# Will this change to a Trainium2 kernel pass its check?

The kernel runs 3 model parts in a row (gptneo, yuan, nllbd) on the 8 cores of one Trainium2 chip. It is written with Tile and Bass and kept as a source tree under src/, which a build step joins into one file. The check builds it, runs it in the instruction-level simulator with the race detector on, and compares the outputs with a reference. The source before the change passes.

## The change

~~~diff
--- a/src/common/arena.py
+++ b/src/common/arena.py
@@ -1,7 +1,7 @@
 from src.common.types import BF, F32
 KB = 1024
 R1, R2, R3, R4, R5, R6, R7, R8 = (k * KB for k in (0, 32, 64, 88, 120, 152, 160, 162))
-TOP = 204 * KB
+TOP = 206 * KB
 REGIONS = {
     "g_w_up": (R1, (16, 1024), BF),
     "g_w_down": (R2, (8, 2048), BF),
@@ -66,6 +66,9 @@
     "n_qT": (R1 + 31 * KB + 256, (128,), BF),
     "n_kT": (R1 + 31 * KB + 512, (128,), BF),
     "n_mix_own": (R1 + 31 * KB + 768, (128,), BF),
+    "n_gb_a": (R8 + 6 * KB, (8, 2, 64), BF),
+    "n_gb_c": (R8 + 15 * KB, (8, 2, 64), BF),
+    "n_gb_m": (R8 + 42 * KB, (8, 2, 64), BF),
     "n_pay": (R4 + 28 * KB, (140,), BF),
     "n_ckT": (R4 + 29 * KB, (384,), BF),
     "n_cv": (R4 + 30 * KB, (3, 128), BF),
--- a/src/nllbd/norm.py
+++ b/src/nllbd/norm.py
@@ -30,7 +30,8 @@
     dve.wait_ge(sem[f"n_pay_{site}"], ARRIVED)
     aggregate(core, got.bitcast(F32)[:, :, 64:70], small[:, 16:18], EPS, small[:, 18:20], "n_stat", 3 * i)
     pe.wait_ge(sem[f"n_pay_{site}"], ARRIVED)
-    dve.wait_ge(sem["n_rowe"], 2 * i + 2)
+    dve.wait_ge(sem["n_rowa"], i + 1)
+    dve.wait_ge(sem["n_rowv"], i + 1)
     for j, (a, b) in enumerate(PIECES[i]):
         at = POSTS[i] + 2 * j
         products.chain(core, u[j][:, : b - a], [(got[:, r, 0:128], w[:, r, a:b]) for r in range(8)]).then_inc(sem["n_u"], 1)
--- a/src/nllbd/plan.py
+++ b/src/nllbd/plan.py
@@ -1,7 +1,7 @@
 from src.common.exchange import ARRIVED
 from src.nllbd.config import SITES
 from src.yuan.plan import NEXT, SOURCES
-SEMS = ["n_rows", "n_rowe", "n_mem", "n_meme", "n_pay", "n_payt", "n_paye", "n_payc", "n_stat", "n_u", "n_post"]
+SEMS = ["n_gb", "n_rows", "n_rowa", "n_rowv", "n_mem", "n_meme", "n_pay", "n_payt", "n_paye", "n_payc", "n_stat", "n_u", "n_post"]
 SEMS += ["n_flip", "n_flipe", "n_sc", "n_max", "n_exp", "n_prob", "n_pt", "n_pte", "n_ptv", "n_mix", "n_mixe", "n_x", "n_xc", "n_xs"]
 SEMS += ["n_ht", "n_hida", "n_hidv", "n_dn", "n_dna", "n_dnv", "n_y2", "n_y2e", "n_clear", "n_y1_left", "n_y2_left"]
 SLOTS = [f"n_pay_{s}" for s in SITES] + ["n_mix_a", "n_mix_c", "n_parts"]
--- a/src/nllbd/prepare.py
+++ b/src/nllbd/prepare.py
@@ -2,24 +2,36 @@
 from src.common.vectors import ROWS, WIDTHS, first
 from src.nllbd.config import BIAS, COL, SITES, WIDTH
 from src.nllbd.plan import W_CQ, W_QKV, W_UP
-VECTORS = [(f"nllbd_g_{s}", f"nllbd_b_{s}") for s in SITES]
-def row(core, i, j):
-    pe, act, mem, sem = core.nc.tensor, core.nc.scalar, core.mem, core.sem
+def columns(core):
+    pool, mem, sem = core.nc.gpsimd, core.mem, core.sem
+    pool.wait_ge(sem["y_qkv"], 2)
+    for s in SITES:
+        for j, v in enumerate("gb"):
+            at = first(ROWS, f"nllbd_{v}_{s}")
+            vec = mem["vec_bf"][:, at : at + 8].unsqueeze(2).to_broadcast([128, 8, 64])
+            pool.tensor_copy(mem[f"n_gb_{s}"][:, :, j, :], vec).then_inc(sem["n_gb"], 1)
+def rows(core, i):
+    pe, act, dve, mem, sem = core.nc.tensor, core.nc.scalar, core.nc.vector, core.mem, core.sem
     site = SITES[i]
     w, ps, cols = mem[("n_w_qkv", "n_w_cq", "n_w_up")[i]], mem["n_rowp"][:, : WIDTH[site]], slice(COL[site], COL[site] + WIDTH[site])
     for load in (range(W_QKV, W_QKV + 3), [W_CQ], [W_UP])[i]:
         pe.wait_ge(sem[RING_NAMES[load % RING]], 16 * (load // RING + 1))
+    pe.wait_ge(sem["n_gb"], 6)
     pe.wait_ge(sem["y_mix"], 2)
-    pe.wait_ge(sem["n_rowe"], 2 * i + j)
+    pe.wait_ge(sem["n_rowa"], i)
+    pe.wait_ge(sem["n_rowv"], i)
     pe.wait_ge(sem["n_meme"], (4, 4, 5)[i])
-    at = first(ROWS, VECTORS[i][j])
+    b = first(WIDTHS, BIAS[site])
     for r in range(8):
-        vec = mem["vec_bf"][:, at + r : at + r + 1].to_broadcast([128, 128])
-        x = pe.matmul(ps, vec, w[:, r, :], start=r == 0, stop=r == 7 and j == 0)
-    if j == 1:
-        b = first(WIDTHS, BIAS[site])
-        x = pe.matmul(ps, mem["ones"][0:1, :], mem["brow"][0:1, b : b + WIDTH[site]], start=False, stop=True)
+        if r == 7:
+            pe.matmul(ps[64:128], mem["ones"][0:1, 0:64], mem["brow"][0:1, b : b + WIDTH[site]], start=False, stop=False)
+        gb = mem[f"n_gb_{site}"][:, r].rearrange("p v c -> p (v c)")
+        x = pe.matmul(ps, gb, w[:, r, :], start=r == 0, stop=r == 7)
     x.then_inc(sem["n_rows"], 1)
-    act.wait_ge(sem["n_rows"], 2 * i + j + 1)
-    act.copy(mem["n_rows"][:, j, cols], ps).then_inc(sem["n_rowe"], 1)
+    for eng, half, j, done in ((act, ps[0:64], 0, "n_rowa"), (dve, ps[64:128], 1, "n_rowv")):
+        eng.wait_ge(sem["n_rows"], i + 1)
+        for to in (slice(0, 64), slice(64, 128)):
+            out = mem["n_rows"][to, j, cols]
+            x = act.copy(out, half) if eng is act else dve.tensor_copy(out, half)
+        x.then_inc(sem[done], 1)
 
--- a/src/nllbd/sources.py
+++ b/src/nllbd/sources.py
@@ -27,7 +27,8 @@
     pe, act, mem, sem = core.nc.tensor, core.nc.scalar, core.mem, core.sem
     pe.wait_ge(sem[RING_NAMES[W_CV % RING]], 16 * (W_CV // RING + 1))
     pe.wait_ge(sem["n_meme"], 4)
-    pe.wait_ge(sem["n_rowe"], 4)
+    pe.wait_ge(sem["n_rowa"], 2)
+    pe.wait_ge(sem["n_rowv"], 2)
     at = first(WIDTHS, "nllbd_b_cv")
     for c in range(3):
         for r in range(8):
--- a/src/schedule.py
+++ b/src/schedule.py
@@ -34,6 +34,7 @@
     project.run(core)
     rotary.turn(core)
     rotary.flip(core)
+    prepare.columns(core)
     for n in range(16, 32):
         scores.cached(core, 0, [2 * n - 32, 2 * n - 31])
         keys.transpose(core, [n])
@@ -52,7 +53,7 @@
     values.run(core, 1, range(3))
     values.close(core, 1)
     values.send(core)
-    prepare.row(core, 0, 0)
+    prepare.rows(core, 0)
     warm.run(core, 3, "warm", core.mem["y_v1"][:, 0, :])
     output.run(core, 0)
     norms.send(core, 0, core.mem["y1_own"][:, 0:128], core.mem["y1_own"][:, 0:128])
@@ -60,13 +61,11 @@
     mem = core.mem
     w = mem["n_w_qkv"].rearrange("p r n -> p (r n)")[:, 0:512]
     stream.issue(core, core.nc.scalar, nllbd.late(core, "a"), nllbd.W_O)
-    prepare.row(core, 0, 1)
     norms.project(core, 0)
     total.clear(core)
     queries.run(core, 0)
     attend.run(core, 0)
-    prepare.row(core, 1, 0)
-    prepare.row(core, 1, 1)
+    prepare.rows(core, 1)
     output.run(core, 1)
     residual.add(core, 0)
     norms.send(core, 1, mem["n_x"], mem["n_x_bf"])
@@ -77,7 +76,7 @@
     output.send(core)
     queries.run(core, 1)
     attend.run(core, 1)
-    prepare.row(core, 2, 0)
+    prepare.rows(core, 2)
     warm.run(core, 1, "warm", w)
     residual.add(core, 1)
     norms.send(core, 2, mem["n_x"], mem["n_x_bf"])
@@ -85,8 +84,7 @@
     exchange.settle(core, "n_y1")
 def finish(core):
     w = core.mem["n_w_qkv"].rearrange("p r n -> p (r n)")[:, 0:512]
-    prepare.row(core, 2, 1)
-    warm.run(core, 3, "warm", w)
+    warm.run(core, 9, "warm", w)
     norms.project(core, 2)
     ffn.run(core)
     warm.run(core, 9, "n_rowp", w)
~~~

## Review

The diff raises TOP to 206 KB and places n_gb_a, n_gb_c and n_gb_m at R8 plus 6, 15 and 42 KB in src/common/arena.py. Which other regions lie on those bytes?

~~~text
$ cat -n src/common/arena.py | sed -n '1,80p'
1	from src.common.types import BF, F32
2	KB = 1024
3	R1, R2, R3, R4, R5, R6, R7, R8 = (k * KB for k in (0, 32, 64, 88, 120, 152, 160, 162))
4	TOP = 204 * KB
5	REGIONS = {
6	    "g_w_up": (R1, (16, 1024), BF),
7	    "g_w_down": (R2, (8, 2048), BF),
8	    "y_k0": (R4, (32, 512), BF),
9	    "y_w_qkv": (R3, (16, 3, 256), BF),
10	    "y_k1": (R1, (32, 512), BF),
11	    "y_v0": (R2, (32, 512), BF),
12	    "y_v1": (R5, (32, 512), BF),
13	    "y_w_o0": (R8 + 26 * KB, (16, 128), BF),
14	    "y_w_o1": (R3, (16, 128), BF),
15	    "n_w_qkv": (R3 + 8 * KB, (8, 384), BF),
16	    **{f"n_w_{n}": (R3 + k * KB, (8, 128), BF) for n, k in (("o", 14), ("ck", 16), ("cv", 18), ("cq", 20), ("co", 22))},
17	    "n_w_up": (R4, (8, 512), BF),
18	    "n_w_down": (R4 + 8 * KB, (4, 1024), BF),
19	    "n_memT": (R4 + 22 * KB, (8, 3, 128), BF),
20	    "y_qx": (R6, (32, 128), BF),
21	    "y_px": (R7, (2, 32, 4, 4), BF),
22	}
23	GPTNEO = {
24	    "g_x": (R8, (2048,), BF),
25	    "g_xn": (R8 + 4 * KB, (2048,), BF),
26	    "g_hT": (R8 + 8 * KB, (16, 128), BF),
27	    "g_hidT": (R8 + 12 * KB, (8, 128), BF),
28	    "g_part": (R8 + 14 * KB, (8, 256), BF),
29	    "g_got": (R8 + 18 * KB, (8, 256), BF),
30	}
31	YUAN = {
32	    "y_y0T": (R8, (16, 128), BF),
33	    "y_t1": (R8 + 4 * KB, (4, 2, 64), F32),
34	    "y_t2": (R8 + 6 * KB, (4, 2, 64), F32),
35	    "y_qkv": (R8 + 8 * KB, (6, 128), BF),
36	    "y_qm": (R8 + 9 * KB + 512, (2, 128), BF),
37	    "y_km": (R8 + 10 * KB, (2, 128), BF),
38	    "y_vT": (R8 + 10 * KB + 512, (2, 128), BF),
39	    "y_diag": (R8 + 11 * KB, (128,), BF),
40	    "y_pv": (R8 + 14 * KB, (2, 128), F32),
41	    "y_s": (R8 + 12 * KB, (132,), F32),
42	    "y_p": (R8 + 12 * KB + 544, (132,), F32),
43	    "y_pb": (R8 + 13 * KB + 128, (128,), BF),
44	    "y_pt": (R8 + 13 * KB + 384, (4, 32), BF),
45	    "y_sq": (R8 + 14 * KB, (2048,), BF),
46	    "y_mix": (R8 + 18 * KB, (8, 2, 128), BF),
47	}
48	NLLBD = {
49	    "n_mem": (R8, (3, 1024), BF),
50	    "n_rows": (R1, (2, 1024), F32),
51	    "n_z": (R1 + 8 * KB, (512,), F32),
52	    "n_out": (R1 + 10 * KB, (512,), BF),
53	    "n_got": (R1 + 11 * KB, (8, 140), BF),
54	    "n_mixes": (R1 + 14 * KB, (8, 128), BF),
55	    "n_p": (R1 + 16 * KB, (2, 384), BF),
56	    "n_pb": (R1 + 19 * KB, (2, 384), BF),
57	    "n_pT": (R1 + 21 * KB, (2, 3, 128), BF),
58	    "n_part": (R1 + 23 * KB, (8, 128), BF),
59	    "n_parts": (R1 + 25 * KB, (8, 128), BF),
60	    "y2": (R1 + 27 * KB, (8, 128), BF),
61	    "n_hidT": (R1 + 29 * KB, (4, 128), BF),
62	    "n_x": (R1 + 30 * KB, (128,), F32),
63	    "n_x_bf": (R1 + 30 * KB + 512, (128,), BF),
64	    "n_x_lo": (R1 + 30 * KB + 768, (128,), BF),
65	    "n_y2_own": (R1 + 31 * KB, (128,), BF),
66	    "n_qT": (R1 + 31 * KB + 256, (128,), BF),
67	    "n_kT": (R1 + 31 * KB + 512, (128,), BF),
68	    "n_mix_own": (R1 + 31 * KB + 768, (128,), BF),
69	    "n_pay": (R4 + 28 * KB, (140,), BF),
70	    "n_ckT": (R4 + 29 * KB, (384,), BF),
71	    "n_cv": (R4 + 30 * KB, (3, 128), BF),
72	}
73	KEPT = {
74	    "y0": (R8 + 22 * KB, (8, 256), BF),
75	    "y1": (R8 + 26 * KB, (8, 256), BF),
76	    "brow": (R8 + 30 * KB, (3072,), BF),
77	    "y0_own": (R8 + 36 * KB, (256,), BF),
78	    "y_mix_own": (R8 + 36 * KB + 512, (2, 128), BF),
79	    "y1_own": (R8 + 37 * KB, (256,), BF),
80	    "y0_res": (R8 + 37 * KB + 512, (2, 128), BF),
~~~

n_gb_a covers R8 plus 6 to 8 KB, where y_t2 and half of g_xn lie; n_gb_c covers R8 plus 15 to 17 KB, inside y_sq and g_part, behind y_pv. What lies at R8 plus 42 KB?

~~~text
$ cat -n src/common/arena.py | sed -n '80,140p'
80	    "y0_res": (R8 + 37 * KB + 512, (2, 128), BF),
81	    "x_own": (R8 + 38 * KB, (256,), BF),
82	    "vrow": (R8 + 38 * KB + 512, (128,), BF),
83	    "mask": (R8 + 38 * KB + 768, (128,), BF),
84	    "ident": (R8 + 39 * KB, (128,), BF),
85	    "ones": (R8 + 39 * KB + 256, (128,), BF),
86	    "cs": (R8 + 39 * KB + 512, (2, 64), BF),
87	    "vec": (R8 + 40 * KB, (96,), F32),
88	    "vec_bf": (R8 + 40 * KB + 384, (96,), BF),
89	    "small": (R8 + 40 * KB + 576, (40,), F32),
90	    "half": (R8 + 40 * KB + 736, (1,), F32),
91	    "gown": (R8 + 40 * KB + 768, (3,), F32),
92	}
93	SBUF = REGIONS | GPTNEO | YUAN | NLLBD | KEPT
94	PSUM = {
95	    "vec_p": (7, (96,), BF),
96	    "cs_p": (7, (128,), F32),
97	    **{f"t{i}": (i, (4, 128), BF) for i in range(4)},
98	    **{f"g_dn{i}": (i, (2, 256), F32) for i in range(4)},
99	    **{f"g_up{i}": (4 + i, (4, 128), F32) for i in range(2)},
100	    "g_y0": (6, (256,), F32),
101	    **{f"y_kt{i}": ((4, 5, 7)[i], (2, 512), BF) for i in range(3)},
102	    "y_qk": (6, (4, 2, 64), F32),
103	    "y_v": (0, (256,), F32),
104	    "y_tp": (1, (6, 128), BF),
105	    "y_sn": (1, (2, 128), F32),
106	    "y_pn": (1, (128,), F32),
107	    **{f"y_sc{i}": (2 + i, (4, 4, 32), F32) for i in range(2)},
108	    **{f"y_mx{i}": ((0, 6)[i], (128,), F32) for i in range(2)},
109	    **{f"y_y1{c}": ((2, 5)[c], (128,), F32) for c in range(2)},
110	    "n_u0": (0, (256,), F32),
111	    "n_u1": (4, (256,), F32),
112	    "n_mx": (0, (128,), F32),
113	    "n_payp": (1, (128,), BF),
114	    "n_qp": (1, (128,), BF),
115	    "n_kp": (5, (128,), BF),
116	    **{f"n_htp{c}": ((1, 5)[c], (2, 128), BF) for c in range(2)},
117	    **{f"n_sc{h}": (2 + h, (384,), F32) for h in range(2)},
118	    **{f"n_dn{h}": (2 + h, (512,), F32) for h in range(2)},
119	    **{f"n_pt{h}": (4 + h, (3, 128), BF) for h in range(2)},
120	    "n_rowp": (6, (512,), F32),
121	    **{f"n_memp{c}": ((4, 5, 7)[c], (8, 128), BF) for c in range(3)},
122	    "n_memk": (5, (384,), F32),
123	    "n_memv": (6, (3, 128), F32),
124	    "n_y": (7, (128,), F32),
125	    "warm": (5, (512,), F32),
126	}
~~~

R8 plus 42 KB starts behind gown, the highest entry, and n_gb_m ends at 206 KB; how TOP is used was not shown. Which lines of src use TOP, the four overlapped tiles y_t2, y_sq, g_part and g_xn, the old n_rowe, or the awaited y_qkv?

~~~text
$ grep -rnE '\bTOP\b|y_t2|y_sq\b|g_part|g_xn\b|n_rowe|"y_qkv"|g_got|y_diag' src
src/gptneo/down.py:6:    w, hidT, part = mem["g_w_down"], mem["g_hidT"], mem["g_part"]
src/gptneo/norm.py:9:    small, xn = mem["small"], mem["g_xn"]
src/gptneo/norm.py:14:    dve.tensor_scalar(xn, mem["g_x"], small[:, 24:25], small[:, 27:28], ALU.subtract, ALU.mult).then_inc(sem["g_xn"], 1)
src/gptneo/norm.py:18:    pe.wait_ge(sem["g_xn"], 1)
src/gptneo/reduce.py:8:    scatter(core, core.mem["g_got"], core.mem["g_part"], "g_parts", "sent")
src/gptneo/reduce.py:16:    pe.wait_ge(sem["g_parts"], ARRIVED)
src/gptneo/reduce.py:17:    products.add(core, acc, [mem["g_got"][:, r] for r in range(8)], stop=True).then_inc(sem["g_y0p"], 1)
src/gptneo/plan.py:2:SEMS = ["g_in", "g_own", "g_norm", "g_xn", "g_tp", "g_hTa", "g_hTv", "g_up", "g_hid", "g_dn", "g_pa", "g_pv", "g_y0p", "g_y0"]
src/gptneo/plan.py:3:SLOTS = ["g_parts", "g_y0_all"]
src/nllbd/norm.py:33:    dve.wait_ge(sem["n_rowe"], 2 * i + 2)
src/nllbd/sources.py:30:    pe.wait_ge(sem["n_rowe"], 4)
src/nllbd/plan.py:4:SEMS = ["n_rows", "n_rowe", "n_mem", "n_meme", "n_pay", "n_payt", "n_paye", "n_payc", "n_stat", "n_u", "n_post"]
src/nllbd/plan.py:16:    return [(core.mem["n_mem"], core.ins["nllbd_mem"][:, :].rearrange("(c p) d -> p c d", p=128), [("y_qkv", 2)]), *w]
src/nllbd/prepare.py:13:    pe.wait_ge(sem["n_rowe"], 2 * i + j)
src/nllbd/prepare.py:24:    act.copy(mem["n_rows"][:, j, cols], ps).then_inc(sem["n_rowe"], 1)
src/common/arena.py:4:TOP = 204 * KB
src/common/arena.py:25:    "g_xn": (R8 + 4 * KB, (2048,), BF),
src/common/arena.py:28:    "g_part": (R8 + 14 * KB, (8, 256), BF),
src/common/arena.py:29:    "g_got": (R8 + 18 * KB, (8, 256), BF),
src/common/arena.py:34:    "y_t2": (R8 + 6 * KB, (4, 2, 64), F32),
src/common/arena.py:35:    "y_qkv": (R8 + 8 * KB, (6, 128), BF),
src/common/arena.py:39:    "y_diag": (R8 + 11 * KB, (128,), BF),
src/common/arena.py:45:    "y_sq": (R8 + 14 * KB, (2048,), BF),
src/common/memory.py:1:from src.common.arena import PSUM, SBUF, TOP
src/common/memory.py:6:        slab = nc.alloc_sbuf_tensor("arena", [128, TOP], U8)
src/common/exchange.py:5:LANDING = ["g_got", "y0", "y_mix", "n_got", "n_mixes", "n_parts"]
src/yuan/values.py:10:        pe.wait_ge(sem["y_qkv"], 2)
src/yuan/project.py:16:    act.activation(mem["y_sq"], y0, ACT.Square, accum_out=small[:, 0:1]).then_inc(sem["y_norm"], 1)
src/yuan/plan.py:3:SEMS = ["y_kt", "y_kta", "y_ktv", "y_norm", "y_tp", "y_hTa", "y_hTv", "y_proj", "y_rot", "y_qkv", "y_q", "y_qm", "y_qe", "y_sn", "y_sc"]
src/yuan/softmax.py:36:    dve.tensor_scalar(mem["y_diag"], mem["ident"], mem["small"][:, 8:9], None, ALU.mult).then_inc(sem["y_dg"], 1)
src/yuan/softmax.py:38:    pe.matmul(mem["y_pn"], mem["ones"], mem["y_diag"], start=True, stop=True).then_inc(sem["y_pn"], 1)
src/yuan/rotary.py:5:    qk, t1, t2, r = mem["y_qk"], mem["y_t1"], mem["y_t2"], mem["small"][:, 2:3]
src/yuan/rotary.py:6:    out = mem["y_qkv"]
src/yuan/rotary.py:18:    dve.tensor_tensor(turned[:, :, 1, :], t1[:, :, 1, :], t2[:, :, 1, :], ALU.add).then_inc(sem["y_qkv"], 1)
src/yuan/rotary.py:21:    act.activation(out[:, 4:6, :].rearrange("p a b -> p (a b)"), mem["y_v"], ACT.Copy, scale=r).then_inc(sem["y_qkv"], 1)
src/yuan/rotary.py:26:    pe.wait_ge(sem["y_qkv"], 2)
src/yuan/rotary.py:29:        i = pe.transpose(tp[:, b, :], mem["y_qkv"][:, b, :], mem["ident"])
~~~

src/common/memory.py:6 allocates the arena with TOP bytes per partition, n_rowe is left nowhere outside the hunks, and src/yuan/rotary.py:18 and 21 increment y_qkv. Do the accesses to y_t2 in rotary.py come before both increments, and which engines make them?

~~~text
$ cat -n src/yuan/rotary.py | sed -n '1,50p'
1	from src.common.types import ACT, ALU
2	def turn(core):
3	    nc, mem, sem = core.nc, core.mem, core.sem
4	    act, dve = nc.scalar, nc.vector
5	    qk, t1, t2, r = mem["y_qk"], mem["y_t1"], mem["y_t2"], mem["small"][:, 2:3]
6	    out = mem["y_qkv"]
7	    turned = out[:, 0:4, :].rearrange("p a (b c) -> p a b c", b=2)
8	    cos = mem["cs"][:, 0:1, :].to_broadcast([128, 8, 64])
9	    sin = mem["cs"][:, 1:2, :].to_broadcast([128, 4, 64])
10	    dve.wait_ge(sem["vec"], 5)
11	    dve.wait_ge(sem["y_norm"], 3)
12	    dve.wait_ge(sem["y_proj"], 1)
13	    dve.scalar_tensor_tensor(t1.rearrange("p a b c -> p (a b) c"), qk.rearrange("p a b c -> p (a b) c"), r, cos, ALU.mult, ALU.mult)
14	    dve.scalar_tensor_tensor(t2[:, :, 0, :], qk[:, :, 1, :], r, sin, ALU.mult, ALU.mult)
15	    dve.scalar_tensor_tensor(t2[:, :, 1, :], qk[:, :, 0, :], r, sin, ALU.mult, ALU.mult).then_inc(sem["y_rot"], 1)
16	    dve.wait_ge(sem["y_rot"], 1)
17	    dve.tensor_tensor(turned[:, :, 0, :], t1[:, :, 0, :], t2[:, :, 0, :], ALU.subtract)
18	    dve.tensor_tensor(turned[:, :, 1, :], t1[:, :, 1, :], t2[:, :, 1, :], ALU.add).then_inc(sem["y_qkv"], 1)
19	    act.wait_ge(sem["y_norm"], 3)
20	    act.wait_ge(sem["y_proj"], 2)
21	    act.activation(out[:, 4:6, :].rearrange("p a b -> p (a b)"), mem["y_v"], ACT.Copy, scale=r).then_inc(sem["y_qkv"], 1)
22	def flip(core):
23	    nc, mem, sem = core.nc, core.mem, core.sem
24	    pe, dve = nc.tensor, nc.vector
25	    tp = mem["y_tp"]
26	    pe.wait_ge(sem["y_qkv"], 2)
27	    pe.wait_ge(sem["y_hTv"], 2)
28	    for b in range(6):
29	        i = pe.transpose(tp[:, b, :], mem["y_qkv"][:, b, :], mem["ident"])
30	    i.then_inc(sem["y_q"], 1)
31	    dve.wait_ge(sem["y_q"], 1)
32	    rearranged(core, 0, "y_qm").then_inc(sem["y_qm"], 1)
33	    expand(core, 0)
34	    rearranged(core, 2, "y_km")
35	    dve.tensor_copy(mem["y_vT"], tp[:, 4:6, :]).then_inc(sem["y_qe"], 1)
36	def rearranged(core, b, name):
37	    rows = core.mem["y_tp"][:, b : b + 2, :].rearrange("p h (s g l) -> p s l h g", s=2, l=2)
38	    for s in range(2):
39	        i = core.nc.vector.tensor_copy(core.mem[name][:, s].rearrange("p (l h g) -> p l h g", l=2, h=2), rows[:, s])
40	    return i
41	def expand(core, s):
42	    dve, mem, sem = core.nc.vector, core.mem, core.sem
43	    qx = mem["y_qx"].rearrange("p g m -> p (g m)")
44	    dve.wait_ge(sem["y_qm"], 1)
45	    if s == 0:
46	        dve.wait_ge(sem["zeros"], 1)
47	    else:
48	        dve.wait_ge(sem["y_sc"], 32)
49	    for i in range(4):
50	        x = dve.tensor_copy(qx[:, 32 * i :: 129][:, 0:32], mem["y_qm"][:, s, 32 * i : 32 * i + 32])
~~~

src/yuan/project.py:16 writes y_sq on the scalar engine and increments y_norm; n_gb_c lies in its bytes. Do the following waits in project.py lead from that write to the y_qkv increments?

~~~text
$ cat -n src/yuan/project.py | sed -n '1,50p'
1	from src.common import flip, products
2	from src.common.exchange import ARRIVED
3	from src.common.norm import root
4	from src.common.stream import RING, RING_NAMES
5	from src.common.types import ACT
6	from src.common.vectors import ROWS, first
7	from src.yuan.config import BLOCKS, EPS, WIDTH
8	from src.yuan.plan import W_QKV
9	def run(core):
10	    nc, mem, sem = core.nc, core.mem, core.sem
11	    pe, act = nc.tensor, nc.scalar
12	    y0, y0T, small, w = mem["y0"].rearrange("p r n -> p (r n)"), mem["y_y0T"], mem["small"], mem["y_w_qkv"]
13	    pe.wait_ge(sem["g_y0_all"], ARRIVED)
14	    flip.blocks(core, y0, y0T, mem["vec"][:, first(ROWS, "yuan_g_a") :][:, 0:16], None, "y_tp", "y_hTa", "y_hTv")
15	    act.wait_ge(sem["g_y0_all"], ARRIVED)
16	    act.activation(mem["y_sq"], y0, ACT.Square, accum_out=small[:, 0:1]).then_inc(sem["y_norm"], 1)
17	    root(core, small[:, 0:1], 1.0 / WIDTH, EPS, small[:, 1:3], "y_norm", 1)
18	    for i in (W_QKV, W_QKV + 1):
19	        pe.wait_ge(sem[RING_NAMES[i % RING]], 16 * (i // RING + 1))
20	    pe.wait_ge(sem["g_y0"], 1)
21	    pe.wait_ge(sem["y_hTa"], 2)
22	    pe.wait_ge(sem["y_hTv"], 2)
23	    qk, v = mem["y_qk"].rearrange("p a b c -> p (a b c)"), mem["y_v"]
24	    products.chain(core, qk, [(y0T[:, k, :], w[:, k, 0:2, :].rearrange("p a n -> p (a n)")) for k in range(BLOCKS)]).then_inc(sem["y_proj"], 1)
25	    i = W_QKV + 2
26	    pe.wait_ge(sem[RING_NAMES[i % RING]], 16 * (i // RING + 1))
27	    products.chain(core, v, [(y0T[:, k, :], w[:, k, 2, :]) for k in range(BLOCKS)]).then_inc(sem["y_proj"], 1)
~~~

y_t2 is used on the vector engine before its y_qkv increment (rotary.py:14-18), y_sq is written before the scalar one (project.py:16, rotary.py:21). Open: vec_bf before the gpsimd copies, queue blocking, the SBUF limit, g_part. Which lines touch gpsimd, vec_bf or the vec semaphore?

~~~text
$ grep -rnE 'gpsimd|vec_bf|"vec"|alloc_|n_rows|n_rowp|mem\["ones"\]|mem\["brow"\]' src
src/gptneo/norm.py:20:        eng.wait_ge(sem["vec"], 3)
src/gptneo/norm.py:21:    gain, bias = (mem["vec"][:, first(ROWS, n) :][:, 0:16] for n in ("gptneo_g_m", "gptneo_b_m"))
src/gptneo/reduce.py:5:    sem, pool = core.sem, core.nc.gpsimd
src/gptneo/reduce.py:11:    pe, dve, pool = nc.tensor, nc.vector, nc.gpsimd
src/gptneo/reduce.py:14:    products.row(core, acc, mem["brow"][0:1, at : at + 256])
src/gptneo/plan.py:15:    pool, mem, sem = core.nc.gpsimd, core.mem, core.sem
src/gptneo/up.py:13:        pe.matmul(mem[f"g_up{m // 4}"][:, m % 4, :], mem["brow"][0:1, at + 128 * m : at + 128 * m + 128], mem["ones"][0:1, :], start=m % 4 == 0, stop=False, skip_group_check=True)
src/nllbd/norm.py:8:    pe, act, dve, pool = nc.tensor, nc.scalar, nc.vector, nc.gpsimd
src/nllbd/norm.py:29:    w, rows = mem[("n_w_qkv", "n_w_cq", "n_w_up")[i]], mem["n_rows"][:, :, COL[site] : COL[site] + WIDTH[site]]
src/nllbd/reduce.py:7:    pe, dve, pool = nc.tensor, nc.vector, nc.gpsimd
src/nllbd/reduce.py:10:    products.row(core, acc, mem["brow"][0:1, at : at + 128])
src/nllbd/reduce.py:23:    pool, mem, sem = core.nc.gpsimd, core.mem, core.sem
src/nllbd/sources.py:23:    pe.matmul(mem["n_memk"], mem["brow"][0:1, at : at + 128], mem["ones"][0:1, 0:1].to_broadcast([1, 384]), start=False, stop=True).then_inc(sem["n_mem"], 1)
src/nllbd/sources.py:35:        x = pe.matmul(mem["n_memv"][:, c, :], mem["ones"][0:1, :], mem["brow"][0:1, at : at + 128], start=False, stop=True, skip_group_check=True)
src/nllbd/plan.py:4:SEMS = ["n_rows", "n_rowe", "n_mem", "n_meme", "n_pay", "n_payt", "n_paye", "n_payc", "n_stat", "n_u", "n_post"]
src/nllbd/ffn.py:7:    pe, act, dve, pool = nc.tensor, nc.scalar, nc.vector, nc.gpsimd
src/nllbd/prepare.py:9:    w, ps, cols = mem[("n_w_qkv", "n_w_cq", "n_w_up")[i]], mem["n_rowp"][:, : WIDTH[site]], slice(COL[site], COL[site] + WIDTH[site])
src/nllbd/prepare.py:17:        vec = mem["vec_bf"][:, at + r : at + r + 1].to_broadcast([128, 128])
src/nllbd/prepare.py:21:        x = pe.matmul(ps, mem["ones"][0:1, :], mem["brow"][0:1, b : b + WIDTH[site]], start=False, stop=True)
src/nllbd/prepare.py:22:    x.then_inc(sem["n_rows"], 1)
src/nllbd/prepare.py:23:    act.wait_ge(sem["n_rows"], 2 * i + j + 1)
src/nllbd/prepare.py:24:    act.copy(mem["n_rows"][:, j, cols], ps).then_inc(sem["n_rowe"], 1)
src/nllbd/attend.py:7:    pe, act, dve, pool = nc.tensor, nc.scalar, nc.vector, nc.gpsimd
src/nllbd/residual.py:12:    products.row(core, acc, mem["brow"][0:1, at : at + 128])
src/schedule.py:21:    pid = core.nc.gpsimd.partition_id()
src/schedule.py:92:    warm.run(core, 9, "n_rowp", w)
src/common/products.py:7:    return core.nc.tensor.matmul(acc, core.mem["ones"][0:1, :], bias, start=True, stop=stop)
src/common/norm.py:3:    dve, pool, s = core.nc.vector, core.nc.gpsimd, core.sem[sem]
src/common/arena.py:50:    "n_rows": (R1, (2, 1024), F32),
src/common/arena.py:87:    "vec": (R8 + 40 * KB, (96,), F32),
src/common/arena.py:88:    "vec_bf": (R8 + 40 * KB + 384, (96,), BF),
src/common/arena.py:120:    "n_rowp": (6, (512,), F32),
src/common/core.py:6:        self.sem = {n: tc.alloc_semaphore(n) for n in names}
src/common/core.py:7:        self.sem |= {n: tc.alloc_semaphore(n, fresh=True) for n in remote}
src/common/consts.py:4:    pool, mem, sem = core.nc.gpsimd, core.mem, core.sem["const"]
src/common/consts.py:7:    pool.memset(mem["ones"], 1.0)
src/common/consts.py:14:    pool, mem, sem = core.nc.gpsimd, core.mem, core.sem
src/common/vectors.py:2:NAMES = ["vrow", "brow", "vec", "gown"]
src/common/vectors.py:18:        act.dma_start(mem["brow"][0:1, at : at + width], src).then_inc(sem["brow"], 16)
src/common/vectors.py:23:    pe.transpose(mem["vec_p"], mem["vrow"][0:96, :], mem["ident"][0:96, 0:96]).then_inc(sem["vec"], 1)
(63 lines in all)
~~~

The hunks of src/schedule.py move prepare calls between others. What stands before and after prepare.columns, each prepare.rows and the last warm.run, in program order?

~~~text
$ cat -n src/schedule.py | sed -n '14,93p'
14	    gptneo.load_input(core)
15	    vectors.load(core)
16	    mem, sync = core.mem, core.nc.sync
17	    stream.issue(core, sync, gptneo.stream(core), gptneo.UP)
18	    stream.issue(core, sync, yuan.stream(core, sync.partition_id(), nllbd.sources(core), nllbd.projections(core)), gptneo.END)
19	    consts.build(core)
20	    norm.run(core)
21	    pid = core.nc.gpsimd.partition_id()
22	    gptneo.own_input(core, pid)
23	    vectors.own_gains(core, pid)
24	    consts.build_late(core)
25	    up.run(core)
26	    vectors.spread_turns(core)
27	    down.run(core)
28	    reduce.send_parts(core)
29	    keys.transpose(core, range(0, 8))
30	    reduce.run(core)
31	    output.residual(core, pid)
32	    keys.transpose(core, range(8, 16))
33	    warm.run(core, 16, "y_sc0", mem["y_k0"][:, 0, :])
34	    project.run(core)
35	    rotary.turn(core)
36	    rotary.flip(core)
37	    for n in range(16, 32):
38	        scores.cached(core, 0, [2 * n - 32, 2 * n - 31])
39	        keys.transpose(core, [n])
40	    scores.new(core)
41	    rotary.expand(core, 1)
42	    softmax.run(core, 0)
43	    scores.cached(core, 1, range(16))
44	    softmax.new_value(core, 0)
45	    sources.flip(core)
46	    scores.cached(core, 1, range(16, 32))
47	    sources.keys(core)
48	    values.run(core, 0, range(2))
49	    softmax.run(core, 1)
50	    values.close(core, 0)
51	    softmax.new_value(core, 1)
52	    values.run(core, 1, range(3))
53	    values.close(core, 1)
54	    values.send(core)
55	    prepare.row(core, 0, 0)
56	    warm.run(core, 3, "warm", core.mem["y_v1"][:, 0, :])
57	    output.run(core, 0)
58	    norms.send(core, 0, core.mem["y1_own"][:, 0:128], core.mem["y1_own"][:, 0:128])
59	def decode(core):
60	    mem = core.mem
61	    w = mem["n_w_qkv"].rearrange("p r n -> p (r n)")[:, 0:512]
62	    stream.issue(core, core.nc.scalar, nllbd.late(core, "a"), nllbd.W_O)
63	    prepare.row(core, 0, 1)
64	    norms.project(core, 0)
65	    total.clear(core)
66	    queries.run(core, 0)
67	    attend.run(core, 0)
68	    prepare.row(core, 1, 0)
69	    prepare.row(core, 1, 1)
70	    output.run(core, 1)
71	    residual.add(core, 0)
72	    norms.send(core, 1, mem["n_x"], mem["n_x_bf"])
73	    residual.keep(core, 0)
74	    stream.issue(core, core.nc.scalar, nllbd.late(core, "c"), nllbd.W_CO)
75	    sources.values(core)
76	    norms.project(core, 1)
77	    output.send(core)
78	    queries.run(core, 1)
79	    attend.run(core, 1)
80	    prepare.row(core, 2, 0)
81	    warm.run(core, 1, "warm", w)
82	    residual.add(core, 1)
83	    norms.send(core, 2, mem["n_x"], mem["n_x_bf"])
84	    residual.keep(core, 1)
85	    exchange.settle(core, "n_y1")
86	def finish(core):
87	    w = core.mem["n_w_qkv"].rearrange("p r n -> p (r n)")[:, 0:512]
88	    prepare.row(core, 2, 1)
89	    warm.run(core, 3, "warm", w)
90	    norms.project(core, 2)
91	    ffn.run(core)
92	    warm.run(core, 9, "n_rowp", w)
93	    total.run(core)
~~~

schedule.py keeps prepare.rows(1) before sources.values and puts prepare.rows(2) before the finish warm. The list was cut, so the writer of vec_bf was not shown. Does lib set an SBUF limit that an arena of 206 KB exceeds?

~~~text
$ grep -rnE 'skip_group_check|tile_position|pending_zero|(192|206|207|208) ?\* ?1024|212992|SBUF_(SIZE|USABLE|BYTES)|usable|accumulation group|sbuf_.*size' lib/concourse
(library or docs, not printed)
~~~

src/common/vectors.py:23 makes vec_p on the tensor engine and increments vec; the lines behind it were not shown. Which engine writes vec_bf, and which count of vec covers that write?

~~~text
$ cat -n src/common/vectors.py | sed -n '1,55p'
1	import concourse.bass as bass
2	NAMES = ["vrow", "brow", "vec", "gown"]
3	ROWS = {"gptneo_g_m": 16, "gptneo_b_m": 16, "yuan_g_a": 16}
4	ROWS |= {f"nllbd_{v}_{s}": 8 for s in "acm" for v in "gb"}
5	WIDTHS = {"gptneo_b_up": 1024, "gptneo_b_down": 256, "yuan_cos": 64, "yuan_sin": 64}
6	WIDTHS |= {f"nllbd_b_{n}": 512 if n == "up" else 128 for n in ("q", "k", "v", "cq", "up", "o", "co", "down", "ck", "cv")}
7	def first(table, name):
8	    names = list(table)
9	    return sum(table[n] for n in names[: names.index(name)])
10	def load(core):
11	    act, mem, ins, sem = core.nc.scalar, core.mem, core.ins, core.sem
12	    for n, rows in ROWS.items():
13	        at = first(ROWS, n)
14	        act.dma_start(mem["vrow"][at : at + rows, :], ins[n][:].rearrange("(r p) -> r p", p=128)).then_inc(sem["vrow"], 16)
15	    for n, width in WIDTHS.items():
16	        at = first(WIDTHS, n)
17	        src = ins[n][:, :] if n.startswith("yuan") else ins[n][:].unsqueeze(0)
18	        act.dma_start(mem["brow"][0:1, at : at + width], src).then_inc(sem["brow"], 16)
19	def turn(core):
20	    pe, dve, mem, sem = core.nc.tensor, core.nc.vector, core.mem, core.sem
21	    pe.wait_ge(sem["const"], 3)
22	    pe.wait_ge(sem["vrow"], 16 * len(ROWS))
23	    pe.transpose(mem["vec_p"], mem["vrow"][0:96, :], mem["ident"][0:96, 0:96]).then_inc(sem["vec"], 1)
24	    dve.wait_ge(sem["vec"], 1)
25	    dve.tensor_copy(mem["vec"], mem["vec_p"]).then_inc(sem["vec"], 1)
26	    dve.tensor_copy(mem["vec_bf"], mem["vec_p"]).then_inc(sem["vec"], 1)
27	def spread_turns(core):
28	    pe, dve, mem, sem = core.nc.tensor, core.nc.vector, core.mem, core.sem
29	    at = first(WIDTHS, "yuan_cos")
30	    pe.wait_ge(sem["brow"], 16 * len(WIDTHS))
31	    pe.wait_ge(sem["vec"], 3)
32	    pe.matmul(mem["cs_p"], mem["ones"][0:1, :], mem["brow"][0:1, at : at + 128], start=True, stop=True).then_inc(sem["vec"], 1)
33	    dve.wait_ge(sem["vec"], 4)
34	    dve.tensor_copy(mem["cs"].rearrange("p a b -> p (a b)"), mem["cs_p"]).then_inc(sem["vec"], 1)
35	def own_gains(core, pid):
36	    pool, mem, sem = core.nc.gpsimd, core.mem, core.sem
37	    pool.wait_ge(sem["vec"], 3)
38	    for i, s in enumerate("acm"):
39	        x = pool.tensor_copy(mem["gown"][:, i : i + 1], mem["vec"][:, bass.ds(pid + first(ROWS, f"nllbd_g_{s}"), 1)])
40	    x.then_inc(sem["gown"], 1)
~~~

vec_bf is written at vectors.py:26 and own_gains waits vec 3 on gpsimd, ahead of columns. The lib list pointed to sbuf_usable_end in isa_rust.pyi:40 and bass_core_rust.pyi:1026. Which number do docs give for the usable SBUF, and which rule for matmul groups over partitions?

~~~text
$ grep -rnE 'sbuf_usable_end|[Uu]sable|20[0-9](\.[0-9]+)? ?Ki?B|192 ?Ki?B|group.{0,60}(start|partition|pending|bank)|(start|stop)=.{0,60}(group|partition|bank)|base partition|PSUM.*partition (offset|32|64)' docs
(library or docs, not printed)
~~~

The docs (memories/01-sbuf.md:288) give about 207.87 KiB usable, above 206; by memories/02-psum.md:169 the group check accepts a start=False matmul inside an open group if all that it adds onto was written by that group and it does not add into some elements while overwriting others. Open: whether the vector engine, now waiting in prepare.rows, blocks a weight load. Which semaphores does nllbd/plan.py make each load wait for?

~~~text
$ cat -n src/nllbd/plan.py | sed -n '1,50p'
1	from src.common.exchange import ARRIVED
2	from src.nllbd.config import SITES
3	from src.yuan.plan import NEXT, SOURCES
4	SEMS = ["n_rows", "n_rowe", "n_mem", "n_meme", "n_pay", "n_payt", "n_paye", "n_payc", "n_stat", "n_u", "n_post"]
5	SEMS += ["n_flip", "n_flipe", "n_sc", "n_max", "n_exp", "n_prob", "n_pt", "n_pte", "n_ptv", "n_mix", "n_mixe", "n_x", "n_xc", "n_xs"]
6	SEMS += ["n_ht", "n_hida", "n_hidv", "n_dn", "n_dna", "n_dnv", "n_y2", "n_y2e", "n_clear", "n_y1_left", "n_y2_left"]
7	SLOTS = [f"n_pay_{s}" for s in SITES] + ["n_mix_a", "n_mix_c", "n_parts"]
8	REMOTE = ["n_y1_first", "n_y2_first"]
9	MEM, W_CK, W_CV = (SOURCES + i for i in range(3))
10	W_QKV, W_CQ = NEXT, NEXT + 4
11	W_O, W_UP, W_CO, W_DOWN = (NEXT + i for i in (5, 6, 7, 8))
12	def rows(core, n):
13	    return core.ins["nllbd_w_" + n][:, :].rearrange("(r p) n -> p r n", p=128)
14	def sources(core):
15	    w = [(core.mem["n_w_" + n], core.ins["nllbd_w_" + n][:, :].rearrange("(p r) n -> p r n", p=128), [("y_proj", 2)]) for n in ("ck", "cv")]
16	    return [(core.mem["n_mem"], core.ins["nllbd_mem"][:, :].rearrange("(c p) d -> p c d", p=128), [("y_qkv", 2)]), *w]
17	def projections(core):
18	    w = core.mem["n_w_qkv"]
19	    loads = [(w[:, :, 128 * i : 128 * i + 128], rows(core, n), []) for i, n in enumerate("qkv")]
20	    return loads + [(core.mem["n_w_cq"], rows(core, "cq"), [("y_mixes", ARRIVED)])]
21	def late(core, site):
22	    return [(core.mem["n_w_" + n], rows(core, n), [(f"n_pay_{site}", ARRIVED)]) for n in {"a": ("o", "up"), "c": ("co", "down")}[site]]
~~~

The hunk in nllbd/norm.py puts two waits in front of the vector reads of n_rows. Which engine reads rows in this file, and do the send and project parts hold vector work that the earlier wait on n_rows could block?

~~~text
$ cat -n src/nllbd/norm.py | sed -n '1,60p'
1	from src.common import products
2	from src.common.exchange import ARRIVED, gather
3	from src.common.norm import aggregate
4	from src.common.types import ACT, ALU, F32
5	from src.nllbd.config import BEFORE, COL, EPS, PIECES, POSTS, SITES, US, WIDTH
6	def send(core, i, x, x_bf):
7	    nc, mem, sem = core.nc, core.mem, core.sem
8	    pe, act, dve, pool = nc.tensor, nc.scalar, nc.vector, nc.gpsimd
9	    pay = mem["n_pay"]
10	    for eng in (pe, dve):
11	        eng.wait_ge(*((sem["y_y1"], 1) if i == 0 else (sem["n_xc"], 2 * i - (eng is pe))))
12	    for eng in (act, dve):
13	        eng.wait_ge(sem["sent"], 16 * BEFORE[i])
14	    pe.transpose(mem["n_payp"], x_bf, mem["ident"]).then_inc(sem["n_payt"], 1)
15	    act.wait_ge(sem["gown"], 1)
16	    act.wait_ge(sem["n_payt"], i + 1)
17	    act.activation(pay[:, 0:128], mem["n_payp"], ACT.Copy, scale=mem["gown"][:, i : i + 1]).then_inc(sem["n_paye"], 1)
18	    dve.bn_stats(pay.bitcast(F32)[:, 64:70], x).then_inc(sem["n_pay"], 1)
19	    pool.wait_ge(sem["n_paye"], i + 1)
20	    pool.wait_ge(sem["n_pay"], i + 1)
21	    if i == 1:
22	        pool.wait_ge(sem["n_clear"], 2)
23	    gather(core, mem["n_got"].bitcast(F32), pay.bitcast(F32), f"n_pay_{SITES[i]}", "sent")
24	def project(core, i):
25	    nc, mem, sem = core.nc, core.mem, core.sem
26	    pe, dve = nc.tensor, nc.vector
27	    site = SITES[i]
28	    got, small, u, z = mem["n_got"], mem["small"], (mem["n_u0"], mem["n_u1"]), mem["n_z"]
29	    w, rows = mem[("n_w_qkv", "n_w_cq", "n_w_up")[i]], mem["n_rows"][:, :, COL[site] : COL[site] + WIDTH[site]]
30	    dve.wait_ge(sem[f"n_pay_{site}"], ARRIVED)
31	    aggregate(core, got.bitcast(F32)[:, :, 64:70], small[:, 16:18], EPS, small[:, 18:20], "n_stat", 3 * i)
32	    pe.wait_ge(sem[f"n_pay_{site}"], ARRIVED)
33	    dve.wait_ge(sem["n_rowe"], 2 * i + 2)
34	    for j, (a, b) in enumerate(PIECES[i]):
35	        at = POSTS[i] + 2 * j
36	        products.chain(core, u[j][:, : b - a], [(got[:, r, 0:128], w[:, r, a:b]) for r in range(8)]).then_inc(sem["n_u"], 1)
37	        dve.wait_ge(sem["n_u"], US[i] + j + 1)
38	        dve.scalar_tensor_tensor(z[:, a:b], rows[:, 0, a:b], small[:, 16:17], u[j][:, : b - a], ALU.mult, ALU.subtract, reverse1=True).then_inc(sem["n_post"], 1)
39	        dve.wait_ge(sem["n_post"], at + 1)
40	        dve.wait_ge(sem["n_stat"], 3 * i + 3)
41	        dve.scalar_tensor_tensor(mem["n_out"][:, a:b], z[:, a:b], small[:, 19:20], rows[:, 1, a:b], ALU.mult, ALU.add).then_inc(sem["n_post"], 1)
~~~

norm.py:33-41 shows the vector engine reading n_rows behind both new waits, and plan.py:19-22 gives the qkv loads no credit, cq the credit y_mixes and the late loads n_pay_a or n_pay_c; the vector bn_stats in send (norm.py:18) is ahead of the gather behind n_pay_a and n_pay_c.

## Verdict

1. The change stores gain and bias columns in three n_gb tiles, makes both rows in one matmul group, and splits the copies over the scalar and vector engines.
2. Space: n_gb_m ends at 206 KB, behind gown (arena.py:91); docs give about 207.87 KiB.
3. n_gb_a lies on y_t2, the heaviest risk. Vector accesses to it (rotary.py:14-18) precede the vector y_qkv increment. n_gb_c lies in y_sq; its scalar write (project.py:16) precedes the scalar increment (rotary.py:21). Columns waits for both. g_xn and g_part lie below y_t1/y_t2 and y_sq, already ordered before those writes if the source passes. y_pv ends at 15 KB, n_mem at 6 KB.
4. vec_bf: written at vectors.py:26; gpsimd waited for vec 3 in own_gains, ahead of columns.
5. PSUM: the half-height bias matmul falls inside the open group and adds only onto elements which that group has written, so the check of 02-psum.md:169 accepts it. Bank 6 is reused by rows(i), and by sources.values, after n_rowa and n_rowv; y_mix and n_meme waits stay.
6. Readers: norm.py:38-41 read n_rows on the vector engine after both waits.
7. Blocking: columns needs no later gpsimd work. Rows keeps its tensor waits, with n_rowe replaced by n_rowa and n_rowv and n_gb added. The qkv loads of rows(0) carry no credit (plan.py:19); W_UP of rows(2) waits for n_pay_a, and norms.send(0) stands ahead of rows(2); W_CQ of rows(1) waits for y_mixes, whose sender was not opened. The producers of y_mix and n_meme were not opened; a cycle there is open but unlikely, as the tensor engine already waited there.

Forecast: passes.

## The check

~~~text
tile_stack_gptneo_yuan_nllbd.py: 40 modules, 1168 lines
Relative error of output 0 in the simulator: 2.730e-03
Relative error of output 1 in the simulator: 3.998e-03
Relative error of output 2 in the simulator: 6.328e-03
1 passed
~~~

## What the pass rests on

The check printed 1 passed, with relative errors 2.730e-03, 3.998e-03 and 6.328e-03. The wait at the head of columns is the guard that orders the gpsimd copies behind the users of y_t2. Without it, does the check report a race on those bytes or another failure?

The gpsimd wait for y_qkv 2 in columns guards the bytes that n_gb_a shares with y_t2 (R8 plus 6 to 8 KB); n_gb_c shares bytes with y_sq (R8 plus 15 to 17 KB). The vector engine writes and reads y_t2 before its increment (rotary.py:14-18), and the scalar engine writes y_sq before its own (project.py:16, rotary.py:21). Without the wait no printed line orders the gpsimd copies with the vector accesses to y_t2, so the race detector should report a conflict.

~~~diff
--- a/src/nllbd/prepare.py
+++ b/src/nllbd/prepare.py
@@ -4,7 +4,6 @@
 from src.nllbd.plan import W_CQ, W_QKV, W_UP
 def columns(core):
     pool, mem, sem = core.nc.gpsimd, core.mem, core.sem
-    pool.wait_ge(sem["y_qkv"], 2)
     for s in SITES:
         for j, v in enumerate("gb"):
             at = first(ROWS, f"nllbd_{v}_{s}")
~~~

Data race: the run likely stops with a RaceCondition between a gpsimd copy into n_gb_a or n_gb_c and the vector accesses to y_t2 or the scalar write of y_sq.

~~~text
tile_stack_gptneo_yuan_nllbd.py: 40 modules, 1167 lines
E   concourse.bass_interp.WorkerRaceCondition: Worker process crashed during simulation: 1 (exit code 1), 2 (exit code 1), 3 (exit code 1), 4 (exit code 1), 5 (exit code 1), 6 (exit code 1), 7 (exit code 1), 8 (exit code 1)
E   Worker 1 raised bass_rust.RaceCondition: Single-core race (core 0)
E   WRITE(timed_kernel/y_t2_814) without proper synchronization with prior op WRITE(timed_kernel/n_gb_a_851) which is Pool instruction #22, but this WRITE is only synchronized with Pool instructions through #21.
E   Prior Instruction I-852 :  PL TensorCopy out=[dt.bfloat16@timed_kernel/n_gb_a_851_set:[[1024, 128], [128, 8], [1, 64]]] in=[dt.bfloat16@timed_kernel/vec_bf_242_set+48:[[96, 128], [1, 8], [0, 64]]]  update:S[n_gb]++1 layer=timed_kernel
E   Current Instruction I-820 : DVE TensorScalarPtr out=[dt.float32@timed_kernel/y_t2_814_set:[[512, 128], [128, 4], [1, 64]]] in=[dt.float32@bank6_set+64:[[512, 128], [128, 4], [1, 64]], dt.float32@timed_kernel/small_219_set+2:[[40, 128], [1, 1]], dt.bfloat16@timed_kernel/cs_459_set+64:[[128, 128], [0, 4], [1, 64]]] op0=AluOpType.mult reverse0=False op1=AluOpType.mult reverse1=False apply_transpose=False is_tensor_scalar_addr=False is_scalar_tensor_tensor=True is_tensor_tensor_scan=False negate_second_output=False  layer=timed_kernel
E   Prior WRITE AP: PhysicalAccessPattern(ap=[[1024, 128], [128, 8], [1, 64]], offset=0, dtype=dt.bfloat16, dynamic_ap_info=None, memref='timed_kernel/n_gb_a_851', memsetref='timed_kernel/n_gb_a_851_set', shape_register=None, bass_ap=None)
E   Current WRITE AP: PhysicalAccessPattern(ap=[[512, 128], [128, 4], [1, 64]], offset=0, dtype=dt.float32, dynamic_ap_info=None, memref='timed_kernel/y_t2_814', memsetref='timed_kernel/y_t2_814_set', shape_register=None, bass_ap=None)
E   Shadow view of prior WRITE:627
E   Shadow view of current WRITE:660
E   Prior Instruction Traceback:
E     File "test_sim_stack_gptneo_yuan_nllbd.py", line 1161, in test_tile_stack_gptneo_yuan_nllbd
E       _rtest()
E     File "test_sim_stack_gptneo_yuan_nllbd.py", line 867, in test_tile_stack_gptneo_yuan_nllbd
E       _ret = tile_stack_gptneo_yuan_nllbd_kernel(tc, ins, outs)
E     File "src/main.py:22, in tile_stack_gptneo_yuan_nllbd_kernel
E       schedule__run(core)
E     File "src/schedule.py:37, in schedule__run
E       nllbd_prepare__columns(core)
E     File "src/nllbd/prepare.py:11, in nllbd_prepare__columns
E       pool.tensor_copy(mem[f"n_gb_{s}"][:, :, j, :], vec).then_inc(sem["n_gb"], 1)
E   Current Instruction Traceback:
E     File "test_sim_stack_gptneo_yuan_nllbd.py", line 1161, in test_tile_stack_gptneo_yuan_nllbd
E       _rtest()
E     File "test_sim_stack_gptneo_yuan_nllbd.py", line 867, in test_tile_stack_gptneo_yuan_nllbd
E       _ret = tile_stack_gptneo_yuan_nllbd_kernel(tc, ins, outs)
E     File "src/main.py:22, in tile_stack_gptneo_yuan_nllbd_kernel
E       schedule__run(core)
E     File "src/schedule.py:35, in schedule__run
E       yuan_rotary__turn(core)
E     File "src/yuan/rotary.py:14, in yuan_rotary__turn
E       dve.scalar_tensor_tensor(t2[:, :, 0, :], qk[:, :, 1, :], r, sin, common_types__ALU.mult, common_types__ALU.mult)
E   caused by RuntimeError: in instruction I-820: OpDebugInfo(OpDebugInfoData { op_name: None, tensorizer_id: None, filename: Some("tile_stack_gptneo_yuan_nllbd.py"), lineno: Some(911), bass_funcname: Some("yuan_rotary__turn"), kernel_name: Some("test_tile_stack_gptneo_yuan_nllbd:timed_kernel"), 
E   (The other workers' errors are in this exception's `raised`, and on stderr.)
1 failed
~~~

## Why

In src/nllbd/prepare.py, columns makes gpsimd wait for y_qkv to reach 2 before it copies into the n_gb tiles. src/common/arena.py places n_gb_a on the bytes of y_t2. In src/yuan/rotary.py the last vector instruction that uses y_t2 is the one that increments y_qkv. With the wait the check passed. Without it, worker 1 raised RaceCondition between the gpsimd copy into n_gb_a and the write of y_t2 at rotary.py:14. That run isolates the wait for y_t2; it does not show that n_gb_c, inside y_sq, needs the wait, and the split copies of n_rows were not tested alone.

Where n_gb_a took the bytes of y_t2, the kernel held with the gpsimd copies behind the y_qkv increments and raced with that wait removed.

Read before the verdict: src/common/arena.py:1-80, src/common/arena.py:80-140, src/yuan/rotary.py:1-50, src/yuan/project.py:1-50, src/schedule.py:14-93, src/common/vectors.py:1-55, src/nllbd/plan.py:1-50, src/nllbd/norm.py:1-60.
